# Will this change to a Trainium2 kernel pass its check?

The kernel runs 3 model parts in a row (bertl, mixerl, mpt1b) on the 8 cores of one Trainium2 chip. It is written with Tile and Bass and kept as a source tree under src/, which a build step joins into one file. The check builds it, runs it in the instruction-level simulator with the race detector on, and compares the outputs with a reference. The source before the change passes.

## The change

~~~diff
--- a/src/bertl/attention.py
+++ b/src/bertl/attention.py
@@ -89,29 +89,28 @@
     yield softmax.divide(k, sums[1], mix[:, :, 1, :], 6)
     softmax.send(k, 0)
     yield Done("mix0_sent")
-    yield Done("mix0", 3.5, 1.8)
+    yield Done("mix0", 2.0, 1.2)
 def owners(k):
     r = oproj.Rows(k, 0)
     yield qkv.augment(k, "q", 1, 128, 640)
-    for t in (1, 2, 3):
-        yield scores.one_tile(k, 1, scores.negated(k, 2), t)
-        if t == 1:
-            k.stream.catch_up(18, k.last_max, k.stream.EARLY)
-        yield k.warmer.step(3)
-        if t < 3:
-            yield k["rows"].spread(t - 1)
+    yield scores.one_tile(k, 1, scores.negated(k, 2), 1)
+    k.stream.catch_up(14, k.last_max, k.stream.EARLY)
+    yield k.warmer.step(3)
+    yield scores.one_tile(k, 1, scores.negated(k, 2), 2)
+    yield k["rows"].spread(0)
+    yield Need("mix0")
+    yield r.turn()
+    yield Idle("v")
+    for h in range(2):
+        yield scores.one_tile(k, 1, scores.negated(k, 2), 3 + h)
+        yield from r.half(h)
     k["columns_b"].flip()
     yield Step(pe=0.1, v=0.3, slack=0.3)
     yield Done("columns_b")
-    yield Need("mix0")
-    yield r.turn()
-    yield Idle("v")
-    yield scores.one_tile(k, 1, scores.negated(k, 2), 4)
-    for h in range(2):
-        yield from r.half(h)
     yield r.normalize()
     for h in range(2):
         yield scores.row(k, 2, (1, 5), h, "s", k.banks.misc)
+    yield k["rows"].spread(1)
     yield softmax.two_blocks(k, 0)
     yield softmax.two_blocks(k, 2)
     yield Idle("v")
--- a/src/bertl/ffn.py
+++ b/src/bertl/ffn.py
@@ -31,7 +31,7 @@
                 yield Done("part1_h2")
             if (n, h) == (1, 0):
                 put_off_down(k)
-                k.stream.catch_up(8, k.last_gelu, k.stream.EARLY)
+                k.stream.catch_up(12, k.last_gelu, k.stream.EARLY)
         yield Done(f"part{n}_up")
         for t in range(a, z):
             yield from down(k, "first", t, "vs")
@@ -50,7 +50,8 @@
     for t in range(4):
         if t == 2:
             yield Done("rest_half")
-            yield Need("delta_sent")
+        if t >= 2:
+            yield Need(("delta_sent", "h2_crit_sent")[t - 2])
         yield from down(k, "rest", t, "ss", 4)
     yield Need("m_crit_landed")
     yield send(k, "rest", 1, 2, 4, k["m_crit_landed"])
--- a/src/bertl/norm_m.py
+++ b/src/bertl/norm_m.py
@@ -23,7 +23,7 @@
     k.stream.catch_up(8, total.last, k.stream.EARLY)
     yield finish(k, "first", total, 96)
 def rest(k):
-    yield Need("m_crit_sent")
+    yield Need("m_rest_sent")
     total = None
     for t in range(4):
         if t % 2 == 0:
--- a/src/mixerl/channel_norm.py
+++ b/src/mixerl/channel_norm.py
@@ -11,14 +11,14 @@
     k["delta_in"].land()
     nc, x2, n = k.nc, k.keep("x2", k.buf("x2")), k.buf("nc")
     k.keep("x2_begun", nc.vector.tensor_tensor(out=x2, in0=k["y0_first"], in1=k["deltaR"].rearrange("p r c -> p (r c)"), op=ALU.add))
-    k.beside_channel_norm(k["x2_begun"])
+    k.warmer.emit(4, rhs=k["deltaR"].rearrange("p r c -> p (r c)")[:, :512])
     norm.normalize(k, n, x2, *norm.stats(k, x2, ROWS, EPS))
     yield Step(v=4.5)
     for i in range(2):
         dst = k.keep(f"h2_crit{i}", k.buf(f"h2_crit{i}"))
         k.keep(f"h2_crit{i}_in", rows_to_all(k, dst, n[i * OWN : (i + 1) * OWN, :]))
         yield Done(f"h2_crit{i}", 2.5, 1.2)
-    k.warmer.emit(8, rhs=n[:, :512])
+    yield Done("h2_crit_sent")
     ps, mine = flip(k, n, ROWS), k.keep("h2T_rest", k.buf("h2T_rest"))
     nc.vector.tensor_copy(out=mine, in_=ps[:, :, CRIT:])
     yield Step(pe=0.5, v=0.6)
@@ -26,6 +26,7 @@
     every = k.keep("h2_rest", k.buf("h2_rest"))
     arrival = to_all(k, every.rearrange("p r j t -> p r (j t)"), k["h2T_rest"].rearrange("p j t -> p (j t)"), after=after)
     k.keep("h2_rest_in", arrival)
+    k.behind_h2_rest()
 def residual(k):
     yield Need("h2_crit1")
     yield Idle("v")
--- a/src/schedule.py
+++ b/src/schedule.py
@@ -26,7 +26,7 @@
     first = lambda n, row, step, after=None: sent.append(
         Outgoing(k, k.buf(f"y0_all_first{n}"), k["y0_first"][32 * n : 32 * n + 32, :], y0, ((2, row, step),), after)
     )
-    k.beside_channel_norm = lambda begun: first(0, 1, 2, begun)
+    k.behind_h2_rest = lambda: first(0, 1, 2)
     yield Need("n3_sent")
     first(1, 0, 2)
     sent.append(Outgoing(k, k.buf("y1_all_crit"), k["y1_crit"], y1, ((2, 1, 2),)))
~~~

## Review

The diff alone shows the edits and not the runner that interprets them. How does src/schedule.py start the generators?

~~~text
$ cat -n src/schedule.py | sed -n '1,80p'
1	from concourse import mybir
2	from src.bertl import attention, ffn as bffn, loads as bloads, norm_m, oproj, qkv
3	from src.common.outputs import Outgoing
4	from src.common.warm import Warmer
5	from src.common.weave import Alone, Done, Idle, Need, Weaver
6	from src.mixerl import channel_ffn, channel_norm, fold, loads as mloads, token_mix, token_norm
7	from src.mpt1b import fold as pfold, loads as ploads, mlp, norm as pnorm
8	ENGINES = {mybir.EngineType.PE, mybir.EngineType.Activation, mybir.EngineType.DVE, mybir.EngineType.SP}
9	def spine(k):
10	    yield from norm_m.first(k)
11	    yield from token_norm.lane(k)
12	    yield from token_mix.lane(k)
13	    yield from channel_norm.lane(k)
14	def tail(k):
15	    yield from channel_ffn.finish(k, "crit")
16	    yield from pnorm.lane(k)
17	def side_work(k):
18	    yield Need("columns_b")
19	    yield Need("mix1_sent")
20	    yield Idle("v")
21	    yield mloads.prepare(k)
22	    yield Idle("v")
23	    yield fold.fold(k)
24	def outputs(k):
25	    y0, y1, sent = k.outs[0], k.outs[1], []
26	    first = lambda n, row, step, after=None: sent.append(
27	        Outgoing(k, k.buf(f"y0_all_first{n}"), k["y0_first"][32 * n : 32 * n + 32, :], y0, ((2, row, step),), after)
28	    )
29	    k.beside_channel_norm = lambda begun: first(0, 1, 2, begun)
30	    yield Need("n3_sent")
31	    first(1, 0, 2)
32	    sent.append(Outgoing(k, k.buf("y1_all_crit"), k["y1_crit"], y1, ((2, 1, 2),)))
33	    first(2, 512, 1)
34	    yield Done("y0_out", 0, 8.7)
35	    yield Need("n3T")
36	    for x in sent:
37	        x.store()
38	    yield Need("m_rest_sent")
39	    yield Need("y0_rest")
40	    rest = Outgoing(k, k.buf("y0_all_rest"), k["y0_rest"], y0, ((4, 768, 1),))
41	    yield Done("y0_rest_out", 0, 5.7)
42	    yield Need("y1_rest")
43	    last = Outgoing(k, k.buf("y1_all_rest"), k["y1_rest"][32:, :], y1, ((2, 0, 2), (2, 512, 1)))
44	    yield Done("y1_out", 3.0, 5.7)
45	    rest.store()
46	    yield Need("p1")
47	    last.store()
48	    yield Need("y2_sent")
49	    for x in k["y2_sent"]:
50	        x.store()
51	def run(k):
52	    with k.tc.manual_schedule(engines=ENGINES):
53	        bloads.load_early(k)
54	        k.warmer = Warmer(k)
55	        qkv.make_room(k)
56	        k.warmer.emit(11)
57	        bloads.load_late(k)
58	        mloads.load_up(k)
59	        ploads.load_up(k)
60	        mloads.load_rest(k)
61	        Weaver(k.warmer).run([
62	            spine(k), tail(k), norm_m.rest(k), channel_ffn.finish(k, "rest"), outputs(k),
63	            Alone(attention.lane(k)), channel_ffn.crit(k), channel_norm.residual(k), mlp.turn(k), side_work(k), pfold.lane(k),
64	            oproj.rest(k), bffn.lane_first(k), bffn.send_half(k), bffn.lane_rest(k), channel_ffn.rest(k), mlp.lane(k),
65	        ])
~~~

The diff changes two catch_up counts. Where are stream, catch_up, banks, warmer and Outgoing defined across src/, and who calls catch_up?

~~~text
$ grep -rnE 'catch_up|^class |EARLY|def (step|emit|spread|turn|half|normalize|misc|single|pair|flip)\b' src
src/mpt1b/mlp.py:11:def turn(k):
src/mpt1b/loads.py:15:class Parts:
src/bertl/norm_m.py:10:        k.stream.catch_up(4, k.last_stats)
src/bertl/norm_m.py:23:    k.stream.catch_up(8, total.last, k.stream.EARLY)
src/bertl/attention.py:99:            k.stream.catch_up(18, k.last_max, k.stream.EARLY)
src/bertl/ffn.py:34:                k.stream.catch_up(8, k.last_gelu, k.stream.EARLY)
src/bertl/scores.py:5:HALF, EARLY = SEG // 2, 512
src/bertl/scores.py:19:            score(k, 0, h, t + i, slice(0, EARLY), ps[:, i, :])
src/bertl/scores.py:28:            score(k, 0, h, t, slice(EARLY, SEG), ps[:, 0, t * 128 : (t + 1) * 128])
src/bertl/scores.py:38:    a, z = ((EARLY, SEG), (0, EARLY))[part]
src/bertl/oproj.py:12:class Rows:
src/bertl/oproj.py:15:    def turn(self):
src/bertl/oproj.py:25:    def half(self, h):
src/bertl/oproj.py:32:    def normalize(self):
src/bertl/oproj.py:49:class HalfRows(Rows):
src/bertl/oproj.py:61:    def normalize(self):
src/common/flip.py:8:def flip(k, src, rows, blocks=8, strided=False, bank=None):
src/common/norm.py:6:class Stats:
src/common/norm.py:24:def normalize(k, out, v, mean, rstd):
src/common/warm.py:5:class Warmer:
src/common/warm.py:9:    def emit(self, n, bank=None, rhs=None):
src/common/warm.py:14:    def step(self, n, bank=None):
src/common/reduce.py:2:class OwnerSum:
src/common/outputs.py:14:class Outgoing:
src/common/arena.py:8:class Buf:
src/common/arena.py:47:class Arena:
src/common/banks.py:4:class Banks:
src/common/banks.py:8:    def pair(self):
src/common/banks.py:10:    def single(self, shape=(128, 512), dtype=F32):
src/common/banks.py:12:    def misc(self, shape=(128, 512), dtype=F32):
src/common/stream.py:3:class Load:
src/common/stream.py:9:class Stream:
src/common/stream.py:10:    EARLY, LATE = 6, 3
src/common/stream.py:12:        self.k, self.queue, self.n, self.used = k, [], 0, self.EARLY
src/common/stream.py:13:        self.ring = [k.tc.alloc_semaphore(f"stream{x}") for x in range(self.EARLY)]
src/common/stream.py:33:    def catch_up(self, n, after, used=LATE):
src/common/rows.py:4:class RowVectors:
src/common/rows.py:8:    def spread(self, i):
src/common/weave.py:4:class Step(NamedTuple):
src/common/weave.py:10:class Need(NamedTuple):
(57 lines in all)
~~~

The grep showed the stream ring in src/common/stream.py: one ring of six semaphores (EARLY), with LATE = 3 as the default of catch_up's used. How are loads queued, and which increments does each ring semaphore take?

~~~text
$ cat -n src/common/stream.py | sed -n '1,60p'
1	from itertools import groupby
2	from src.common.order import wait_for
3	class Load:
4	    def __init__(self, out, in_, tile=None):
5	        self.out, self.in_, self.tile = out, in_, out if tile is None else tile
6	def issue(k, loads, engine=None):
7	    for x in loads:
8	        (engine or k.nc.sync).dma_start(out=x.out, in_=x.in_)
9	class Stream:
10	    EARLY, LATE = 6, 3
11	    def __init__(self, k):
12	        self.k, self.queue, self.n, self.used = k, [], 0, self.EARLY
13	        self.ring = [k.tc.alloc_semaphore(f"stream{x}") for x in range(self.EARLY)]
14	    def add(self, loads, after=None):
15	        for tile, group in groupby(loads, key=lambda x: id(x.tile)):
16	            self.section(list(group), after)
17	    def section(self, loads, after):
18	        k, tile, turns = self.k, loads[0].tile, {}
19	        done = {}
20	        with k.tc.tile_critical(name=f"load{self.n}", done=done) as section:
21	            for x in loads:
22	                landed = self.ring[self.n % self.used]
23	                self.n += 1
24	                if landed in turns:
25	                    k.nc.sync.wait_ge(landed, 16 * turns[landed])
26	                turns[landed] = turns.get(landed, 0) + 1
27	                k.nc.sync.dma_start(out=x.out, in_=x.in_).then_inc(landed, 16)
28	            done.update({(sem, 16 * n): [tile] for sem, n in turns.items()})
29	        if after is not None:
30	            wait_for(k, section, after, "the links have room then")
31	    def put_off(self, loads):
32	        self.queue += loads
33	    def catch_up(self, n, after, used=LATE):
34	        self.used = used
35	        self.add(self.queue[:n], after)
36	        del self.queue[:n]
37	def by_partition(k, name, weight):
38	    t = k.keep(name, k.buf(name))
39	    return [Load(t, weight.rearrange("(p j) n -> p j n", p=128))]
40	def by_rows(k, name, weight, parts=1, slot=0):
41	    t = k.keep(name, k.buf(name, slot))
42	    view = weight.rearrange("(j p) n -> p j n", p=128)
43	    n = view.shape[1]
44	    step = n // parts
45	    return [Load(t[:, a : a + step, :], view[:, a : a + step, :], t) for a in range(0, n, step)]
~~~

The grep shows oproj.Rows with turn, half and normalize at lines 12 to 32 of src/bertl/oproj.py. Which banks and vectors do they read, and does any of them need columns_b?

~~~text
$ cat -n src/bertl/oproj.py | sed -n '1,80p'
1	from concourse import mybir
2	from src.bertl.config import EPS, FIRST, K_STEPS, OWNED, PARTS, REST, WIDTHS
3	from src.common import norm
4	from src.common.exchange import to_all
5	from src.common.flip import flip
6	from src.common.mm import chain_steps
7	from src.common.tokens import OWN
8	from src.common.weave import Done, Need, Step, mm
9	ALU = mybir.AluOpType
10	def column(c, tokens):
11	    return c.unsqueeze(2).broadcast_to([128, K_STEPS, tokens])
12	class Rows:
13	    def __init__(self, k, g):
14	        self.k, self.g, self.rows = k, g, OWNED[g]
15	    def turn(self):
16	        k, g, rows = self.k, self.g, self.rows
17	        k[f"mix{g}_in"].land()
18	        self.mixT = k.buf(f"mixT{g}")
19	        ps = flip(k, k[f"mixR{g}"].rearrange("p r f -> p (r f)"), rows)
20	        self.turned = k.nc.vector.tensor_tensor(out=self.mixT, in0=ps, in1=column(k["b_v"], rows), op=ALU.add)
21	        return Step(pe=0.5, v=0.15 + rows * 0.0084)
22	    def steps(self):
23	        k, g = self.k, self.g
24	        return [(k.consts.eye_ones[g], k[f"x_own{g}"])] + [(self.mixT[:, j, :], k["w_o"][:, j, :]) for j in range(K_STEPS)]
25	    def half(self, h):
26	        k, cols = self.k, slice(h * 512, (h + 1) * 512)
27	        if h == 0:
28	            self.halves, self.stats = [k.banks.single()[: self.rows, :] for _ in range(2)], norm.Stats(k, self.rows)
29	        yield from chain_steps(k, self.halves[h], [(lhs, rhs[:, cols]) for lhs, rhs in self.steps()], 512, 3)
30	        self.stats.add(self.halves[h])
31	        yield Step(v=0.7, slack=0.7)
32	    def normalize(self):
33	        k = self.k
34	        mean, rstd = self.stats.finish(EPS)
35	        self.n1 = k.buf(f"n1_{self.g}")
36	        for h, acc in enumerate(self.halves):
37	            norm.normalize(k, self.n1[:, h * 512 : (h + 1) * 512], acc, mean, rstd)
38	        return Step(v=2.7)
39	    def turn_back(self):
40	        self.normed = flip(self.k, self.n1, self.rows)
41	        return Step(pe=0.4)
42	    def share(self, n):
43	        k, (_, a, z), width = self.k, PARTS[n], WIDTHS[n]
44	        x1T, tmp = k.keep(f"x1T{n}", k.buf(f"x1T{n}")), k.buf(f"x1_tmp{n}")
45	        k.nc.vector.tensor_tensor(out=tmp, in0=self.normed[:, :, a * OWN : z * OWN], in1=column(k["g_a"], width), op=ALU.mult)
46	        k.nc.vector.tensor_tensor(out=x1T, in0=tmp, in1=column(k["b_a"], width), op=ALU.add)
47	        yield Step(pe=0.2, v=1.0)
48	        yield from publish(k, n, width)
49	class HalfRows(Rows):
50	    def project(self):
51	        k, n = self.k, self.rows
52	        self.acc, self.stats = k.banks.misc(), norm.Stats(k, 2 * n)
53	        for j, (lhs, rhs) in enumerate(self.steps()):
54	            for h in range(2):
55	                out = self.acc[h * n : (h + 1) * n, :]
56	                k.nc.tensor.matmul(out, lhsT=lhs, rhs=rhs[:, h * 512 : (h + 1) * 512], start=j == 0, stop=j == K_STEPS)
57	            if j % 3 == 2:
58	                yield Step(pe=mm(3, 512))
59	        self.stats.add(self.acc)
60	        yield Step(v=0.7, slack=0.7)
61	    def normalize(self):
62	        k, n, s = self.k, self.rows, self.stats
63	        k.nc.vector.tensor_copy(out=s.st[:n, 1, :], in_=s.st[n : 2 * n, 0, :])
64	        s.rows, s.n = n, 2
65	        s.finish(EPS)
66	        k.nc.vector.tensor_copy(out=s.mv[n : 2 * n, :], in_=s.mv[:n, :])
67	        self.n1 = k.buf(f"n1_{self.g}")
68	        norm.normalize(k, self.n1, self.acc, s.mv[:, 0:1], s.mv[:, 3:4])
69	        return Step(v=2.6)
70	    def turn_back(self):
71	        self.normed = flip(self.k, self.n1, 128, 4)
72	        return Step(pe=0.3)
73	    def share_all(self):
74	        k, n, parts = self.k, self.rows, len(REST)
75	        x1T, tmp = k.buf("x1T_rest"), k.buf("x1_tmp_rest")
76	        gain = k["g_a"].rearrange("p (h c) -> p h c", h=2).unsqueeze(3).broadcast_to([128, 2, 4, n])
77	        bias = k["b_a"].unsqueeze(1).unsqueeze(3).broadcast_to([128, parts, K_STEPS, n // parts])
78	        src = self.normed.rearrange("p c (h n) -> p h c n", h=2)
79	        k.nc.vector.tensor_tensor(out=tmp.rearrange("p (h c) n -> p h c n", h=2), in0=src, in1=gain, op=ALU.mult)
80	        k.nc.vector.tensor_tensor(out=x1T, in0=tmp.rearrange("p j (a t) -> p a j t", a=parts), in1=bias, op=ALU.add)
~~~

oproj.py line 20 reads b_v in Rows.turn, which now runs before columns_b.flip at the owners generator. Does loads.py put b_v in columns_a or columns_b?

~~~text
$ cat -n src/bertl/loads.py | sed -n '1,70p'
1	from src.bertl.config import GROUPS, OWNED
2	from src.bertl.inputs import load_first, load_rest
3	from src.common.columns import Columns
4	from src.common.rows import RowVectors
5	from src.common.stream import Load, by_partition, by_rows, issue
6	from src.common.tokens import OWN, own_rows
7	def load_early(k):
8	    w, nc = k.ins, k.nc
9	    x = load_first(k)
10	    wq, wk, wv = (by_partition(k, f"w_{n}", w[f"bertl_w_{n}"]) for n in "qkv")
11	    issue(k, x[:4] + wq + wk + x[4:] + wv)
12	    k.keep("columns_a", Columns(k, "a", {n: w[f"bertl_{n}"] for n in ("b_q", "b_k", "b_v")}, nc.scalar))
13	    load_rest(k)
14	def load_late(k):
15	    w, nc = k.ins, k.nc
16	    vectors = {n: w[f"bertl_{n}"] for n in ("b_up", "g_a", "b_a", "b_down")}
17	    vectors |= {"b_tu": w["mixerl_b_tu0"], "g_c": w["mixerl_g_c0"], "b_c": w["mixerl_b_c0"], "b_cup": w["mixerl_b_c0up"], "g_p": w["mpt1b_g_m"]}
18	    k.keep("columns_b", Columns(k, "b", vectors, nc.gpsimd))
19	    vectors = {"row_gm": w["bertl_g_m"], "row_bm": w["bertl_b_m"], "row_gt": w["mixerl_g_t0"], "row_bt": w["mixerl_b_t0"]}
20	    k.keep("rows", RowVectors(k, {**vectors, "row_bcd": w["mixerl_b_c0down"]}, nc.gpsimd))
21	    issue(k, by_rows(k, "w_o", w["bertl_w_o"], 2))
22	    issue(k, by_rows(k, "w_up", w["bertl_w_up"]) + by_rows(k, "w_down", w["bertl_w_down"]))
23	def load_own(k):
24	    pid = k.nc.gpsimd.partition_id()
25	    for g, tiles in enumerate(GROUPS):
26	        t, n = k.keep(f"x_own{g}", k.buf(f"x_own{g}")), OWNED[g]
27	        own = [Load(t[i * OWN : (i + 1) * OWN, :], own_rows(k.ins["bertl_x"], tile, pid)) for i, tile in enumerate(range(*tiles))]
28	        issue(k, own + [Load(t[n : n + 1, :], k.ins["bertl_b_o"][:].partition_broadcast(1))], k.nc.gpsimd)
~~~

b_v comes from columns_a at loads.py line 12, so the early turn does not read columns_b. The changed catch_up counts need the queued loads in order. Which lines of src/mpt1b/loads.py put loads on the stream or put them off, and in how many pieces?

~~~text
$ grep -rnE '.*' src/mpt1b/loads.py
1:from src.common.stream import Load
2:def pieces(k, name, weight, run=1024):
3:    view = k.ins[weight].rearrange("(j p) n -> p j n", p=128)
4:    steps, n, loads = view.shape[1] // 4, view.shape[2], []
5:    for x in range(4):
6:        t = k.keep(f"{name}{x}", k.buf(f"{name}{x}"))
7:        loads += [Load(t[:, j, a : a + run], view[:, x * steps + j, a : a + run], t) for j in range(steps) for a in range(0, n, run)]
8:    return loads
9:def load_up(k):
10:    loads = pieces(k, "w_pup", "mpt1b_w_up")
11:    k.stream.add(loads[:12])
12:    k.stream.put_off(loads[12:])
13:def put_off_down(k):
14:    k.stream.put_off(pieces(k, "w_pdown", "mpt1b_w_down"))
15:class Parts:
16:    def __init__(self, k, name, n, steps):
17:        self.parts, self.each = [k[f"{name}{x}"] for x in range(n)], steps // n
18:    def __getitem__(self, at):
19:        p, j, cols = at
20:        return self.parts[j // self.each][p, j % self.each, cols]
~~~

The first twelve w_pup pieces are loaded early; mpt1b/loads.py leaves the others queued and put_off_down adds w_pdown pieces. Which tiles does mixerl/loads.py put on the stream queue, in what order and count?

~~~text
$ cat -n src/mixerl/loads.py | sed -n '1,60p'
1	from concourse import mybir
2	from src.common.stream import Load, by_rows
3	from src.common.tokens import tile_rows
4	from src.common.weave import Step
5	def load_up(k):
6	    raw, vec = k.keep("td_raw", k.buf("td_raw")), k.ins["mixerl_b_td0"]
7	    k.stream.add([Load(raw[:, :256], vec[:512].rearrange("(r q) -> r q", r=2), raw), Load(raw[:, 256:], vec[512:].rearrange("(r q) -> r q", r=2), raw)])
8	    k.stream.add(by_rows(k, "w_cup", k.ins["mixerl_w_c0up"], 4))
9	def load_rest(k):
10	    w = k.ins
11	    tu = k.keep("w_tu", k.buf("w_tu"))
12	    view = w["mixerl_w_tu0"]
13	    k.stream.put_off([Load(tu[:, i, :], tile_rows(view, i), tu) for i in range(6)])
14	    k.stream.put_off(by_rows(k, "w_td", w["mixerl_w_td0"], 4))
15	    k.stream.put_off(by_rows(k, "w_cdown", w["mixerl_w_c0down"], 4))
16	def prepare(k):
17	    nc, raw = k.nc, k["td_raw"]
18	    ps = k.banks.misc((128, 6), mybir.dt.bfloat16)
19	    for at, cols in ((0, slice(1, 256, 2)), (2, slice(0, 255, 2)), (4, slice(256, 384))):
20	        nc.tensor.transpose(ps[:, at : at + 2], raw[:, cols], k.consts.eye[:2, :2])
21	    nc.vector.tensor_copy(out=k.keep("b_td", k.buf("b_td")), in_=ps)
22	    return Step(pe=0.3, v=0.2)
~~~

one_tile(4) now falls between half(0) and half(1). Which banks does one_tile take in scores.py?

~~~text
$ cat -n src/bertl/scores.py | sed -n '1,80p'
1	from concourse import mybir
2	from src.bertl.config import HEAD, HEADS, SEG
3	from src.common.weave import Step
4	ALU, AXIS = mybir.AluOpType, mybir.AxisListType
5	HALF, EARLY = SEG // 2, 512
6	def negated(k, n):
7	    name = f"negm{n}"
8	    return k[name] if name in k.kept else k.keep(name, k.buf("negm", n))
9	def score(k, seg, h, t, keys, out):
10	    rows = slice(h * HEAD, (h + 1) * HEAD)
11	    k.nc.tensor.matmul(out, lhsT=k[f"qT{seg}"][rows, t * 128 : (t + 1) * 128], rhs=k[f"kT{seg}"][rows, keys], start=True, stop=True)
12	def minus_max(k, out, scores, axis=AXIS.X):
13	    k.last_max = k.nc.vector.tensor_reduce(out=out, in_=scores, axis=axis, op=ALU.max, negate=True)
14	def two_tiles(k, t):
15	    mx = k["neg_parts"]
16	    banks = [k.banks.pair() for _ in range(HEADS)]
17	    for i in range(2):
18	        for h, ps in enumerate(banks):
19	            score(k, 0, h, t + i, slice(0, EARLY), ps[:, i, :])
20	    for h, ps in enumerate(banks):
21	        minus_max(k, mx[:, t : t + 2, h, 0], ps)
22	    return Step(pe=0.55, v=2.3, slack=1.2)
23	def last_keys(k):
24	    mx = k["neg_parts"]
25	    banks = [k.banks.pair() for _ in range(HEADS)]
26	    for t in range(4):
27	        for h, ps in enumerate(banks):
28	            score(k, 0, h, t, slice(EARLY, SEG), ps[:, 0, t * 128 : (t + 1) * 128])
29	    for h, ps in enumerate(banks):
30	        minus_max(k, mx[:, :, h, 1], ps[:, 0, :].rearrange("p (t c) -> p t c", t=4))
31	    return Step(pe=0.35, v=1.2, slack=0.7)
32	def join_parts(k):
33	    mx = k["neg_parts"]
34	    k.nc.vector.tensor_tensor(out=negated(k, 0)[:, :4, :], in0=mx[:, :, :, 0], in1=mx[:, :, :, 1], op=ALU.min)
35	    return Step(v=0.1)
36	def tile_5(k, part):
37	    mx = k["mx5"] if part else k.keep("mx5", k.buf("mx5"))
38	    a, z = ((EARLY, SEG), (0, EARLY))[part]
39	    banks = [k.banks.misc() for _ in range(HEADS)]
40	    for h, ps in enumerate(banks):
41	        score(k, 1, h, 0, slice(a, z), ps[:, : z - a])
42	    for h, ps in enumerate(banks):
43	        minus_max(k, mx[:, h, part : part + 1], ps[:, : z - a])
44	    if part:
45	        k.nc.vector.tensor_tensor(out=negated(k, 1)[:, 0, :], in0=mx[:, :, 0], in1=mx[:, :, 1], op=ALU.min)
46	    return Step(pe=0.3 if part else 0.1, v=1.4 if part else 0.4, slack=1.4)
47	def row_5(k):
48	    negm, ps = negated(k, 1), k.banks.misc((128, HEADS, 128), mybir.dt.bfloat16)
49	    for h in range(HEADS):
50	        k.nc.tensor.transpose(ps[HEAD : HEAD + 1, h, :], negm[:, 0, h : h + 1], k.consts.eye)
51	    k.nc.vector.tensor_copy(out=k["qA1"][HEAD : HEAD + 1, :, :128], in_=ps[HEAD : HEAD + 1, :, :])
52	    return Step(pe=0.15, v=0.35)
53	def one_tile(k, seg, negm, t):
54	    banks = [k.banks.pair() for _ in range(HEADS)]
55	    for r in range(2):
56	        for h, ps in enumerate(banks):
57	            score(k, seg, h, t, slice(r * HALF, (r + 1) * HALF), ps[:, r, :HALF])
58	    for h, ps in enumerate(banks):
59	        minus_max(k, negm[:, t, h : h + 1], ps[:, :, :HALF], AXIS.XY)
60	    return Step(pe=0.45, v=1.5, slack=0.8)
61	def row(k, which, tiles, h, who, bank):
62	    (a, z), ps, negm, seg = tiles, bank((128, SEG), mybir.dt.bfloat16), negated(k, which), min(which, 1)
63	    n = (z - a) * 128
64	    for t in range(a, z):
65	        k.nc.tensor.transpose(ps[HEAD : HEAD + 1, (t - a) * 128 : (t - a + 1) * 128], negm[:, t, h : h + 1], k.consts.eye)
66	    src, dst = ps[HEAD : HEAD + 1, :n], k[f"qA{seg}"][HEAD : HEAD + 1, h, a * 128 : z * 128]
67	    cost = {who: 0.15 + n / 1000}
68	    k.nc.vector.tensor_copy(out=dst, in_=src) if who == "v" else k.nc.scalar.copy(out=dst, in_=src)
69	    return Step(pe=0.07 * (z - a), slack=0.6, **cost)
~~~

one_tile takes pairs, half takes singles. For the catch_up counts, which lines of src/ name w_cdown, w_tu, w_td, w_pup and markers such as mix1_sent?

~~~text
$ grep -rnE 'w_cdown|w_tu"|w_td"|w_pup|mix1_sent|part1_h2|tok_begun|last_max|deltaR|"n3"|b_rest_sent|y0_rest|m_crit_landed' src
src/mpt1b/norm.py:7:    v, n3 = k["y1_crit"][:ROWS, :], k.buf("n3")
src/mpt1b/norm.py:12:    yield Done("n3", 2.3, 1.6)
src/mpt1b/mlp.py:12:    yield Need("n3")
src/mpt1b/mlp.py:19:    yield Need("w_pup")
src/mpt1b/mlp.py:21:    w_up, w_down = Parts(k, "w_pup", 2, K_STEPS), Parts(k, "w_pdown", 4, HIDDEN_TILES)
src/mpt1b/plan.py:4:    **{f"w_pup{n}": Buf((128, 4, 1024), "load", "end" if n < 2 else "norm") for n in range(4)},
src/mpt1b/plan.py:6:    "n3": Buf((ROWS, 1024), "mffn", "mffn"),
src/mpt1b/fold.py:9:        w, v = k[f"w_pup{j // each}"][:, j % each, :], k[f"w_pup{2 + j // each}"][:, j % each, :]
src/mpt1b/fold.py:14:    yield Done("w_pup")
src/mpt1b/loads.py:10:    loads = pieces(k, "w_pup", "mpt1b_w_up")
src/bertl/norm_m.py:39:    yield Done("y0_rest")
src/bertl/plan.py:56:    "y0_rest": Buf((64, 1024), "mffn", "end"),
src/bertl/attention.py:99:            k.stream.catch_up(18, k.last_max, k.stream.EARLY)
src/bertl/ffn.py:31:                yield Done("part1_h2")
src/bertl/ffn.py:55:    yield Need("m_crit_landed")
src/bertl/ffn.py:56:    yield send(k, "rest", 1, 2, 4, k["m_crit_landed"])
src/bertl/ffn.py:57:    yield Done("b_rest_sent")
src/bertl/ffn.py:60:    yield Need("tok_begun")
src/bertl/ffn.py:61:    yield send(k, "rest", 0, 0, 2, k["tok_begun"])
src/bertl/scores.py:13:    k.last_max = k.nc.vector.tensor_reduce(out=out, in_=scores, axis=axis, op=ALU.max, negate=True)
src/bertl/softmax.py:58:    yield Done("mix1_sent")
src/bertl/oproj.py:87:    yield Need("part1_h2")
src/schedule.py:19:    yield Need("mix1_sent")
src/schedule.py:39:    yield Need("y0_rest")
src/schedule.py:40:    rest = Outgoing(k, k.buf("y0_all_rest"), k["y0_rest"], y0, ((4, 768, 1),))
src/schedule.py:41:    yield Done("y0_rest_out", 0, 5.7)
src/mixerl/plan.py:5:    "w_tu": Buf((128, 6, 512), "load", T),
src/mixerl/plan.py:6:    "w_td": Buf((128, 4, 768), "load", T),
src/mixerl/plan.py:19:    "deltaR": Buf((ROWS, 8, 128), "ffn5", C),
src/mixerl/plan.py:27:    "w_cdown": Buf((128, 4, 1024), "load", Y),
src/mixerl/channel_ffn.py:48:    return down_unit(k, k["w_cdown"], lambda j: hid[:, j, t, :], HIDDEN_TILES, 0, part[:, t, :], who, each)
src/mixerl/channel_ffn.py:67:        k.keep("m_crit_landed", total.last)
src/mixerl/channel_ffn.py:68:        yield Done("m_crit_landed")
src/mixerl/channel_norm.py:13:    k.keep("x2_begun", nc.vector.tensor_tensor(out=x2, in0=k["y0_first"], in1=k["deltaR"].rearrange("p r c -> p (r c)"), op=ALU.add))
src/mixerl/loads.py:11:    tu = k.keep("w_tu", k.buf("w_tu"))
src/mixerl/loads.py:14:    k.stream.put_off(by_rows(k, "w_td", w["mixerl_w_td0"], 4))
src/mixerl/loads.py:15:    k.stream.put_off(by_rows(k, "w_cdown", w["mixerl_w_c0down"], 4))
src/mixerl/token_mix.py:11:    nc, hx, w_tu, w_td = k.nc, k["hx"], k["w_tu"], k["w_td"]
src/mixerl/token_mix.py:18:                k.keep("tok_begun", last)
src/mixerl/token_mix.py:30:    yield Done("tok_begun")
(41 lines in all)
~~~

Queue terms: 4 w_pup3, 6 w_tu, 4 w_td, 4 w_cdown give 18, so 14 leaves w_cdown for the ffn group. w_cdown is now loaded only at the ffn catch_up of ffn.py line 34, after part 1 h 0, and is read at one line, channel_ffn.py 48. Still open is columns.flip between half(1) and normalize: oproj.py line 28 holds two single banks from half(0) to normalize, and columns_b.flip now stands in between. Which pool does each common helper use?

~~~text
$ grep -rnE 'banks\.(pair|single|misc)|pool\(|self\.(_?pairs?|_?singles?|_?miscs?|m|s|p)\b.*(tile|pool)|banks = |bank\(|for .* in .*banks|\.tile\(' src/common
src/common/flip.py:9:    ps = (bank or k.banks.misc)((128, blocks, rows), BF16)
src/common/warm.py:11:            ps, rhs = bank() if bank else self.k.banks.single(), self.z if rhs is None else rhs
src/common/warm.py:19:            self.emit(min(int((z - a) / EVERY), MOST), self.k.banks.misc)
src/common/reduce.py:4:        self.k, self.rows, self.left, self.ps = k, rows, left, k.banks.pair()
src/common/arena.py:50:        self.pool = k.stack.enter_context(k.tc.sbuf_pool(name="arena", bufs=1))
src/common/arena.py:56:        return self.pool.tile(list(b.shape), b.dtype, offset=self.at[name] + slot * b.slot_bytes, name=f"{name}_{self.made}")
src/common/banks.py:6:        pool = lambda name, bufs: k.stack.enter_context(k.tc.psum_pool(name=name, bufs=bufs))
src/common/banks.py:7:        self.pairs, self.singles, self.rest = pool("pairs", PAIRS), pool("singles", SINGLES), pool("rest", REST)
src/common/banks.py:9:        return self.pairs.tile([128, 2, 512], F32, tag="pair", name="pair")
src/common/banks.py:11:        return self.singles.tile(list(shape), dtype, tag="single", name="single")
src/common/banks.py:13:        return self.rest.tile(list(shape), dtype, tag="misc", name="misc")
src/common/rows.py:12:            ps, cols = k.banks.misc(), slice(h * 512, (h + 1) * 512)
src/common/columns.py:15:        ps = k.banks.single((128, 1024), mybir.dt.bfloat16)
src/common/ffn.py:9:    ps = k.banks.single()
src/common/ffn.py:17:    ps = k.banks.pair()
src/common/program.py:15:        self.banks = Banks(self)
src/common/program.py:25:        return self.arena.tile(name, slot)
src/common/program.py:30:        return self.arena.tile(name, self.count(name) % self.arena.buffers[name].slots)
src/common/pipeline.py:10:        banks, n = [k.banks.single() for _ in range(2)], len(units)
src/common/pipeline.py:22:        banks = [k.banks.single((128, columns)) for _ in range(2)]
src/common/pipeline.py:25:            for ps, pairs in zip(banks, chains):
~~~

The grep answered the pool question: columns.py line 15 takes a single and reduce.py and ffn.py line 17 take pairs, but the printed lines did not show the slot counts. Two singles are then live from half(0) to normalize.

## Verdict

1. The change puts columns_b.flip after both r.half and before r.normalize. Previously flip came before half(0).
2. oproj.py line 28 takes both halves from banks.single at half(0). Lines 36 and 37 read both in normalize. columns.py line 15 takes a third single in between.
3. SINGLES was not printed. PSUM likely has eight banks; one_tile needs two pairs (four banks), tile_5 two misc, so SINGLES is likely 2.
4. The third single then gets the slot of halves[0], whose last reader is normalize. The flip waits for normalize, and normalize stands behind the flip, whose copy is likely on the same engine. That is likely a cycle, a deadlock. If Tile instead freed the slot at the allocation, it would be a bad read; the slot wait weighs more.
5. Closed: b_v comes from columns_a (loads.py line 12). The 14 loads (4 w_pup3, 6 w_tu, 4 w_td) leave w_cdown, read at channel_ffn.py line 48, and the 12 then take it with 8 w_pdown. one_tile takes pairs (scores.py line 54). h2_crit_sent follows both sends without a Step.

Forecast: deadlock.

## The check

~~~text
tile_stack_bertl_mixerl_mpt1b.py: 49 modules, 1668 lines
E   concourse.bass_interp.DeadlockException: Deadlock detected!
E   Tile single_889 (needed by I-890, InstMatmult from src/common/columns.py:16) is waiting for a slot of tag 'single' (without tag= or offset=, a tile's tag is its name) of pool 'singles' (bufs=2); all of that tag's slots are held by single_857, single_858.
E   If the tiles on a line above must be live at the same time, raise bufs= for their tag or give some of them another tag.
Core 0 deadlocked waiting for tile slot single_889 (space=PSUM, bytes=262144, tag=Some("single_singles_101")) in I-890
(cores stuck: [0]; every core's waits and its program are in check.log)
1 failed
~~~

## Finding the cause

The check stopped in Tile's scheduler: columns.py line 16 needs a third single, with bufs=2 held by single_857 and single_858. How does Columns.flip use its bank, and which engine empties it?

~~~text
$ cat -n src/common/columns.py | sed -n '1,30p'
1	from concourse import mybir
2	from src.common.stream import Load, issue
3	class Columns:
4	    def __init__(self, k, group, vectors, engine):
5	        self.k, self.raw, self.cols, self.at = k, k.buf(f"rows_{group}"), k.buf(f"cols_{group}"), 0
6	        loads = []
7	        for name, v in vectors.items():
8	            n = v.shape[0] // 128
9	            k.keep(name, self.cols[:, self.at : self.at + n])
10	            loads.append(Load(self.raw[self.at : self.at + n, :], v.rearrange("(j p) -> j p", p=128)))
11	            self.at += n
12	        issue(k, loads, engine)
13	    def flip(self):
14	        k, n = self.k, self.at
15	        ps = k.banks.single((128, 1024), mybir.dt.bfloat16)
16	        k.nc.tensor.transpose(ps[:, :n], self.raw[:n, :], k.consts.eye[:n, :n])
17	        k.nc.vector.tensor_copy(out=self.cols[:, :n], in_=ps[:, :n])
~~~

What does the owners generator of the changed attention.py do before and after the flip?

~~~text
$ cat -n src/bertl/attention.py | sed -n '86,140p'
86	    softmax.weigh_5(k, sums, pT5, 0, 8)
87	    softmax.divide(k, sums[0], mix[:, :, 0, :], 6)
88	    softmax.weigh_5(k, sums, pT5, 8, 10)
89	    yield softmax.divide(k, sums[1], mix[:, :, 1, :], 6)
90	    softmax.send(k, 0)
91	    yield Done("mix0_sent")
92	    yield Done("mix0", 2.0, 1.2)
93	def owners(k):
94	    r = oproj.Rows(k, 0)
95	    yield qkv.augment(k, "q", 1, 128, 640)
96	    yield scores.one_tile(k, 1, scores.negated(k, 2), 1)
97	    k.stream.catch_up(14, k.last_max, k.stream.EARLY)
98	    yield k.warmer.step(3)
99	    yield scores.one_tile(k, 1, scores.negated(k, 2), 2)
100	    yield k["rows"].spread(0)
101	    yield Need("mix0")
102	    yield r.turn()
103	    yield Idle("v")
104	    for h in range(2):
105	        yield scores.one_tile(k, 1, scores.negated(k, 2), 3 + h)
106	        yield from r.half(h)
107	    k["columns_b"].flip()
108	    yield Step(pe=0.1, v=0.3, slack=0.3)
109	    yield Done("columns_b")
110	    yield r.normalize()
111	    for h in range(2):
112	        yield scores.row(k, 2, (1, 5), h, "s", k.banks.misc)
113	    yield k["rows"].spread(1)
114	    yield softmax.two_blocks(k, 0)
115	    yield softmax.two_blocks(k, 2)
116	    yield Idle("v")
117	    yield r.turn_back()
118	    yield from r.share(0)
119	    yield from r.share(1)
120	    for b in (4, 6, 8):
121	        yield softmax.two_blocks(k, b)
122	    yield from softmax.end(k)
123	    yield from r.share(2)
124	def take(steps, microseconds):
125	    for x in steps:
126	        yield x
127	        microseconds -= getattr(x, "pe", 0.0)
128	        if microseconds < 0.5:
129	            return
~~~

The printed message gives two slots for singles and no slot counts for the other pools. Which values do PAIRS, SINGLES and REST have, and how is misc taken?

~~~text
$ grep -rnE '.*' src/common/banks.py
1:from concourse import mybir
2:BF16, F32 = mybir.dt.bfloat16, mybir.dt.float32
3:PAIRS, SINGLES, REST = 2, 2, 2
4:class Banks:
5:    def __init__(self, k):
6:        pool = lambda name, bufs: k.stack.enter_context(k.tc.psum_pool(name=name, bufs=bufs))
7:        self.pairs, self.singles, self.rest = pool("pairs", PAIRS), pool("singles", SINGLES), pool("rest", REST)
8:    def pair(self):
9:        return self.pairs.tile([128, 2, 512], F32, tag="pair", name="pair")
10:    def single(self, shape=(128, 512), dtype=F32):
11:        return self.singles.tile(list(shape), dtype, tag="single", name="single")
12:    def misc(self, shape=(128, 512), dtype=F32):
13:        return self.rest.tile(list(shape), dtype, tag="misc", name="misc")
~~~

The printed summary names only the slot wait of single_889. Which lines of check.log name single_857, single_858 or single_889?

~~~text
$ grep -rnE 'single_857|single_858|single_889' check.log
9269:Core 0 deadlocked waiting for tile slot single_889 (space=PSUM, bytes=262144, tag=Some("single_singles_101")) in instruction I-890
11474:E   Tile single_889 (needed by I-890, InstMatmult from src/common/columns.py:16) is waiting for a slot of tag 'single' (without tag= or offset=, a tile's tag is its name) of pool 'singles' (bufs=2); all of that tag's slots are held by single_857, single_858.
~~~

banks.py confirms two slots per pool, and attention.py shows half, half, flip, normalize in that order at lines 104 to 110. Does the kernel pass when the flip of columns_b takes its bank from the misc pool?

The message names single_889, needed by the transpose at columns.py line 16, with both slots of singles (bufs=2) held by single_857 and single_858. Those are likely the two halves that oproj.py line 28 takes at half(0). normalize reads both at oproj.py lines 36 and 37. The change moved columns_b.flip to attention.py line 107, after both halves and before normalize at line 110, so three singles must be live at once: two halves and the flip's bank. The flip comes before normalize in program order, and its copy (columns.py line 17) and normalize likely both run on the vector engine, whose written order `manual_schedule` keeps here (src/schedule.py lines 8 and 52), so the slot cannot be freed before the flip is done. Before the change the flip stood ahead of half(0). The flip can likely take a misc bank in its new place.

~~~diff
--- a/src/bertl/attention.py
+++ b/src/bertl/attention.py
@@ -104,7 +104,7 @@
     for h in range(2):
         yield scores.one_tile(k, 1, scores.negated(k, 2), 3 + h)
         yield from r.half(h)
-    k["columns_b"].flip()
+    k["columns_b"].flip(k.banks.misc)
     yield Step(pe=0.1, v=0.3, slack=0.3)
     yield Done("columns_b")
     yield r.normalize()
--- a/src/common/columns.py
+++ b/src/common/columns.py
@@ -10,9 +10,9 @@
             loads.append(Load(self.raw[self.at : self.at + n, :], v.rearrange("(j p) -> j p", p=128)))
             self.at += n
         issue(k, loads, engine)
-    def flip(self):
+    def flip(self, bank=None):
         k, n = self.k, self.at
-        ps = k.banks.single((128, 1024), mybir.dt.bfloat16)
+        ps = (bank or k.banks.single)((128, 1024), mybir.dt.bfloat16)
         k.nc.tensor.transpose(ps[:, :n], self.raw[:n, :], k.consts.eye[:n, :n])
         k.nc.vector.tensor_copy(out=self.cols[:, :n], in_=ps[:, :n])
 
~~~

The scheduler likely gets past the flip, since the misc bank of r.turn is read before it and the pool has two slots. The check then likely passes; the risk that remains is a wait on pairs held by norm_m.rest later on.

~~~text
tile_stack_bertl_mixerl_mpt1b.py: 49 modules, 1668 lines
Relative error of output 0 in the simulator: 4.077e-03
Relative error of output 1 in the simulator: 5.290e-03
Relative error of output 2 in the simulator: 6.012e-03
1 passed
~~~

The fix was run again with one part left out at a time (lines of the changed kernel):
- src/bertl/attention.py:107: needed; without it: E   concourse.bass_interp.DeadlockException: Deadlock detected!
- src/common/columns.py:13: needed; without it: E   NameError: name 'bank' is not defined
- src/common/columns.py:15: needed; without it: E   concourse.bass_interp.DeadlockException: Deadlock detected!

## Why

The change moved columns_b.flip in src/bertl/attention.py to line 107, after both calls of r.half and before r.normalize. oproj.py takes two single banks at half(0), and normalize, written behind the flip, reads both; columns.py line 15 took a third in between. banks.py sets SINGLES to 2, and Tile's scheduler stopped at the build: single_889, needed by the transpose at columns.py line 16, waited while single_857 and single_858 held both slots. That these two are the halves is inferred from the order; the printed lines do not name them. With the flip on a misc bank the check passed; without attention.py line 107 or columns.py line 15 of that patch it deadlocked. In these runs, the flip on a single bank between half(1) and normalize failed, whereas a single before half(0), or a misc bank after both halves, held.

Read before the verdict: src/schedule.py:1-80, src/common/stream.py:1-60, src/bertl/oproj.py:1-80, src/bertl/loads.py:1-70, src/mixerl/loads.py:1-60, src/bertl/scores.py:1-80.
